# Will this change to a Trainium2 kernel pass its check?

The kernel runs 3 model parts in a row (siglip, confl, internlm) on the 8 cores of one Trainium2 chip. It is written with Tile and Bass and kept as a source tree under src/, which a build step joins into one file. The check builds it, runs it in the instruction-level simulator with the race detector on, and compares the outputs with a reference. The source before the change passes.

## The change

~~~diff
--- a/src/common/consts.py
+++ b/src/common/consts.py
@@ -1,6 +1,7 @@
 from concourse import mybir
 ALU = mybir.AluOpType
 AX = mybir.AxisListType
+EPS = (1e-06, 1e-05)
 def make(nc, a, s):
     p, v = nc.gpsimd, nc.vector
     ident, sel, gsum, selg, perm, fold = (a[n] for n in ("ident", "sel", "gsum", "selg", "perm", "fold"))
@@ -9,6 +10,10 @@
     p.affine_select(ident[:, :], ident[:, :], [[-1, 128]], ALU.is_equal, 0.0, base=0, channel_multiplier=1).then_inc(s.con_pool, 1)
     v.memset(sel[:, :, :], 0.0)
     v.memset(a["ones"][:, :], 1.0)
+    v.memset(a["ones1"][:, :], 1.0)
+    v.memset(a["eps"][:, :, 0:1], 0.0)
+    for i, eps in enumerate(EPS):
+        v.memset(a["eps"][:, i, 1:2], eps)
     v.wait_ge(s.con_pool, 1)
     v.drain()
     v.tensor_copy(a["ident32"][:, :], ident[:, :])
--- a/src/common/own.py
+++ b/src/common/own.py
@@ -1,7 +1,7 @@
 from concourse import mybir
 from src.common import exchange
 from src.common.exchange import ARRIVE
-from src.common.rsqrt import rsqrt
+from src.common.rsqrt import rsqrt1
 ALU = mybir.AluOpType
 BANK = 5
 BIAS = (0, 1, 4, 5, 6, 7)
@@ -13,12 +13,15 @@
     return (a["selh"], a["selgh"]) if k in DIRECT[h] and k in HALVED else (a["sel"], a["selg"])
 def stat(a, h):
     return a.bank[BANK + h][:, 500:502]
+def epsilon(nc, a, h, k):
+    nc.tensor.matmul(stat(a, h), a["ones1"][:, :], a["eps"][:, k > 0, :], start=True, stop=False, skip_group_check=True)
 def seed(nc, a, s, h, k, W):
     t, ps, direct = nc.tensor, a.f32(BANK + h, W), k in DIRECT[h]
     t.wait_ge(s.own_dve[h], 2 * k + 2)
     t.wait_ge(s.own_act[h], sum(j < k for j in DIRECT[h]))
     if direct:
         t.matmul(ps, a["ident32"][:, :], a["xown"][:, h, 0:W], start=True, stop=False, skip_group_check=True)
+    epsilon(nc, a, h, k)
     t.matmul(ps, ones(a, h, k)[1][:, :], a["brow"][:, BIAS[k], 0:W], start=not direct, stop=False, skip_group_check=True)
 def total(nc, a, s, h, k, W):
     t, ps, recv, sel = nc.tensor, a.f32(BANK + h, W), a[f"recv{h}"], ones(a, h, k)[0]
@@ -46,17 +49,15 @@
     v.scalar_tensor_tensor(mv[:, 1:2], mv[:, 0:1], mv[:, 0:1], mv[:, 1:2], ALU.mult, ALU.add).then_inc(s.own_dve[h], 1)
 def average(nc, a, s, h, k):
     nc.tensor.wait_ge(s.own_dve[h], 2 * k + 3)
-    nc.tensor.matmul(stat(a, h), a["gsum"][:, :], a["mv"][:, h, :], start=True, stop=True, skip_group_check=True).then_inc(s.own_pe[h], 1)
-def moments(nc, a, s, h, k, eps):
+    nc.tensor.matmul(stat(a, h), a["gsum"][:, :], a["mv"][:, h, :], start=False, stop=True, skip_group_check=True).then_inc(s.own_pe[h], 1)
+def moments(nc, a, s, h, k):
     v, ps, tot = nc.vector, stat(a, h), a["tot"][:, h, :]
     v.wait_ge(s.own_pe[h], 2 * k + 3)
-    v.tensor_scalar(tot[:, 1:2], ps[:, 1:2], eps, None, ALU.add)
-    v.drain()
-    v.scalar_tensor_tensor(tot[:, 2:3], ps[:, 0:1], ps[:, 0:1], tot[:, 1:2], ALU.mult, ALU.subtract)
-    return ps[:, 0:1], rsqrt(v, tot[:, 2:3], a["nw"][:, h, :, 0:1])
-def normalize(nc, a, s, h, k, W, eps, gain, bias):
+    v.tensor_scalar(tot[:, 2:3], ps[:, 0:1], ps[:, 0:1], ps[:, 1:2], ALU.mult, ALU.subtract)
+    return ps[:, 0:1], rsqrt1(v, tot[:, 2:3], a["nw"][:, h, :])
+def normalize(nc, a, s, h, k, W, gain, bias):
     v, xn, tmp = nc.vector, a[f"xn{h}"][:, 0:W], a[f"tmp{h}"][:, 0:W]
-    mean, r = moments(nc, a, s, h, k, eps)
+    mean, r = moments(nc, a, s, h, k)
     v.scalar_tensor_tensor(tmp, place(a, h, k, W), mean, gain, ALU.subtract, ALU.mult)
     v.drain()
     v.scalar_tensor_tensor(xn, tmp, r, bias, ALU.mult, ALU.add)
--- a/src/common/plan.py
+++ b/src/common/plan.py
@@ -14,12 +14,13 @@
 def constants():
     yield chain(0, 2176, ("ident", BF, 128, 128), ("sel", BF, 128, 2, 32), ("gsum", F, 128, 128), ("selg", BF, 4, 128),
                 ("perm", BF, 128, 128), ("fold", F, 128, 32), ("ident32", F, 128, 128), ("junk", F, 128, 8), ("ones", F, 128, 1))
+    yield chain(208352, 208896, ("ones1", F, 1, 128), ("eps", F, 1, 2, 2))
     yield chain(2176, 11072, ("biasA", BF, 128, 9), ("gainA", F, 128, 9), ("vecS", F, 128, 64),
                 ("vecC", F, 128, 64), ("taps", F, 128, 17), ("brow", BF, 4, 8, 288), ("qkvb", F, 128, 6))
 def owner():
     both = lambda name, dtype, n: ((name + "0", dtype, 128, n), (name + "1", dtype, 128, n))
     yield chain(11072, 22528, ("xown", F, 128, 2, 288), *both("xn", BF, 288), *both("tmp", F, 288),
-                *both("hsend", BF, 288), ("st", F, 128, 2, 6), ("mv", F, 128, 2, 2), ("tot", F, 128, 2, 4), ("nw", F, 128, 2, 2, 4),
+                *both("hsend", BF, 288), ("st", F, 128, 2, 6), ("mv", F, 128, 2, 2), ("tot", F, 128, 2, 4), ("nw", F, 128, 2, 8),
                 *both("y0_", BF, 288), *both("y1_", BF, 256), ("y2", BF, 128, 256),
                 ("selh", BF, 128, 2, 32), ("selgh", BF, 4, 128))
 def exchange():
--- a/src/common/rsqrt.py
+++ b/src/common/rsqrt.py
@@ -1,19 +1,29 @@
 from concourse import mybir
+from concourse.dve_ops import TENSOR_TENSOR_REDUCE
 ALU = mybir.AluOpType
 I32 = mybir.dt.int32
 MAGIC, STEPS = 1593770737, (1.6214944486454441, 1.889883464723885)
+def guess(v, y, nx):
+    v.drain()
+    v.tensor_scalar(y.bitcast(I32), nx.bitcast(I32), -0.5, float(MAGIC - (1 << 30)), ALU.mult, ALU.add)
+def rsqrt1(v, nx, w):
+    y, p, t, u, r = (w[:, i : i + 1] for i in range(5))
+    guess(v, y, nx)
+    v.drain()
+    v.custom_op(TENSOR_TENSOR_REDUCE, out=p, in0=y, in1=y, s0=STEPS[0], s1=nx, accum_out=t)
+    v.drain()
+    v.custom_op(TENSOR_TENSOR_REDUCE, out=r, in0=t, in1=t, s0=STEPS[1], s1=p, accum_out=u)
+    v.drain()
+    v.tensor_scalar(r, y, t, u, ALU.mult, ALU.mult)
+    return r
 def rsqrt(v, nx, w):
     y, a = w[:, 0, :], w[:, 1, :]
-    v.drain()
-    v.tensor_scalar(y.bitcast(I32), nx.bitcast(I32), -0.5, float(MAGIC - (1 << 30)), ALU.mult, ALU.add)
+    guess(v, y, nx)
     for step in STEPS:
         v.drain()
-        if y.shape[1] == 1:
-            v.scalar_tensor_tensor(a, y, y, nx, ALU.mult, ALU.mult)
-        else:
-            v.tensor_tensor(a, y, y, ALU.mult)
-            v.drain()
-            v.tensor_tensor(a, a, nx, ALU.mult)
+        v.tensor_tensor(a, y, y, ALU.mult)
+        v.drain()
+        v.tensor_tensor(a, a, nx, ALU.mult)
         v.drain()
         v.scalar_tensor_tensor(y, a, step, y, ALU.add, ALU.mult)
     return y
--- a/src/confl/chain.py
+++ b/src/confl/chain.py
@@ -1,5 +1,5 @@
 from src.common import own
-from src.confl.config import EPS, W
+from src.confl.config import W
 MOVES = ((0, 0, 256, 0, 0), (1, 0, 32, 0, 256), (1, 32, 224, 1, 0), (2, 0, 64, 1, 224), (2, 64, 192, 2, 0), (3, 0, 96, 2, 192), (3, 96, 160, 3, 0))
 def collect(nc, a, s, h, k, factor, seeded=False):
     seeded or own.seed(nc, a, s, h, k, W)
@@ -24,10 +24,10 @@
     return a["normL"][:, 2 * n, :], a["normL"][:, 2 * n + 1, :]
 def settle(nc, a, s, h, k, n):
     own.average(nc, a, s, h, k)
-    own.normalize(nc, a, s, h, k, W, EPS, *norm(a, n))
+    own.normalize(nc, a, s, h, k, W, *norm(a, n))
 def final(nc, a, s, h, k):
     v, x, tmp, (gain, bias) = nc.vector, own.place(a, h, k, W), a[f"tmp{h}"][:, 0:W], norm(a, 4)
-    mean, r = own.moments(nc, a, s, h, k, EPS)
+    mean, r = own.moments(nc, a, s, h, k)
     v.scalar_tensor_tensor(tmp, x, mean, gain, own.ALU.subtract, own.ALU.mult)
     v.drain()
     v.scalar_tensor_tensor(a[f"y1_{h}"][:, :], tmp, r, bias, own.ALU.mult, own.ALU.add).then_inc(s.y_dve, 1)
--- a/src/internlm/spread.py
+++ b/src/internlm/spread.py
@@ -1,6 +1,6 @@
 from concourse import mybir
 from src.common import exchange
-from src.common.rsqrt import rsqrt
+from src.common.rsqrt import rsqrt1
 from src.internlm.config import EPS
 ALU = mybir.AluOpType
 BANK = 6
@@ -16,7 +16,7 @@
     v, tot, xn = nc.vector, a["tot"][:, 1, :], a["xn1"][:, 0:256]
     v.wait_ge(s.il_pe, 1)
     v.tensor_scalar(tot[:, 1:2], a.f32(BANK, 1), -1.0 / 256, -EPS, ALU.mult, ALU.add)
-    r = rsqrt(v, tot[:, 1:2], a["nw"][:, 1, :, 0:1])
+    r = rsqrt1(v, tot[:, 1:2], a["nw"][:, 1, :])
     v.drain()
     v.tensor_scalar(xn, a["y1_1"][:, :], r, None, ALU.mult)
     v.drain()
--- a/src/prologue.py
+++ b/src/prologue.py
@@ -29,8 +29,8 @@
 def weights(nc, a, s, stream, ins, rows):
     cplan.norm_rows(nc, s, ins, rows)
     nc.sync.wait_ge(s.gat[1], ARRIVE)
+    splan.load_rows(nc, a, s, stream, ins)
     splan.load_rest(nc, a, s, stream, ins)
-    splan.load_rows(nc, a, s, stream, ins)
     cplan.load(nc, a, stream, ins)
     cplan.norms(nc, a, s, rows)
 def later(nc, a, s, stream, ins):
--- a/src/schedule.py
+++ b/src/schedule.py
@@ -30,7 +30,6 @@
     warm(nc, a, 5, 4)
     schain.settle(nc, a, s, 0)
     own.launch(nc, a, s, 0, 0, 288)
-    cplan.load_gated(nc, a, s, ins, pid)
     schain.collect(nc, a, s, 1)
     warm(nc, a, 4, 4)
     schain.settle(nc, a, s, 1)
@@ -38,6 +37,7 @@
     warm(nc, a, 7, 4)
     up_bias = a["vecS"][:, vs.col["b_up"] : vs.col["b_up"] + 4], S("b_up_t")
     sff.up(nc, a, s, stream, 0, up_bias, {})
+    cplan.load_gated(nc, a, s, ins, pid)
     tables.loaded(nc, s, stream)
     tables.expand(nc, a, s, stream, a["taps"])
     cqkv.clear(nc, a, s)
--- a/src/siglip/attn.py
+++ b/src/siglip/attn.py
@@ -8,12 +8,10 @@
     mix = lambda hd, h: a["mixT"][0:DH, hd, h * 256 : h * 256 + 256]
     for sem in (s.qk_dve, s.qk_act, s.v_act, s.v_dve):
         nc.tensor.wait_ge(sem, 2)
-    for load in (plan.BO, plan.BD):
-        nc.tensor.wait_ge(*stream.at(load))
-    nc.vector.wait_ge(s.norm_in, 128)
     half0 = project(nc, a, s, stream, 0)
     attention.run(nc, a, s, 0, q, k, v, mix, lambda hd: a["qkvb"][0:DH, 4 + hd : 5 + hd], DH, 0, 5, {8: half0[0:3], 9: half0[3:6]})
     mlp.down(project(nc, a, s, stream, 1), {})
+    chain.loaded(nc, s, stream)
     chain.collect(nc, a, s, 0)
 def project(nc, a, s, stream, h):
     lhs = lambda m, u: a["mixT"][:, m, h * 256 + u * 128 : h * 256 + u * 128 + 128]
--- a/src/siglip/chain.py
+++ b/src/siglip/chain.py
@@ -1,10 +1,15 @@
 from src.common import own
-from src.siglip.config import EPS, W
+from src.siglip import plan
+from src.siglip.config import W
+def loaded(nc, s, stream):
+    for load in (plan.BO, plan.BD):
+        nc.tensor.wait_ge(*stream.at(load))
+    nc.vector.wait_ge(s.norm_in, 128)
 def collect(nc, a, s, h):
     own.seed(nc, a, s, h, 0, W)
     own.total(nc, a, s, h, 0, W)
     own.update(nc, a, s, h, 0, W)
 def settle(nc, a, s, h):
     own.average(nc, a, s, h, 0)
-    own.normalize(nc, a, s, h, 0, W, EPS, a["normS"][:, 0, :], a["normS"][:, 1, :])
+    own.normalize(nc, a, s, h, 0, W, a["normS"][:, 0, :], a["normS"][:, 1, :])
 
--- a/src/siglip/config.py
+++ b/src/siglip/config.py
@@ -1,5 +1,5 @@
 D, K, W = 1152, 9, 288
 DH, HEADS, QKV = 72, 2, 144
-SCALE, EPS = 0.11785113, 1e-06
+SCALE = 0.11785113
 FF = [128, 128, 128, 128, 26]
 
--- a/src/siglip/entry.py
+++ b/src/siglip/entry.py
@@ -1,6 +1,6 @@
 from concourse import bass, mybir
 from src.common import own
-from src.siglip.config import EPS, W
+from src.siglip.config import W
 ALU = mybir.AluOpType
 def load(nc, a, s, ins, pid):
     for t in range(4):
@@ -11,12 +11,13 @@
     nc.tensor.wait_ge(s.res_in[h], 32)
     for g in range(4):
         i = nc.tensor.matmul(a.f32(h, W)[32 * g : 32 * g + 32, :], a["ident"][r, r], a["x64"][r, W * g : W * g + W], start=True, stop=True, skip_group_check=True)
+    own.epsilon(nc, a, h, -1)
     i.then_inc(s.res_pe, 1)
     nc.vector.wait_ge(s.res_pe, h + 1)
     own.rows(nc, a, s, h, a.f32(h, W))
 def settle(nc, a, s, h):
     v = nc.vector
-    mean, r = own.moments(nc, a, s, h, -1, EPS)
+    mean, r = own.moments(nc, a, s, h, -1)
     v.drain()
     v.tensor_scalar(a[f"xn{h}"][:, :], a.f32(h, W), mean, r, ALU.subtract, ALU.mult)
     own.turn(nc, a, s, h, W)
~~~

## Review

The diff moves constants, loads and waits and adds ones1 and eps at bytes 208352 to 208896 in src/common/plan.py. The question is how chain checks sizes and whether the other chains leave the bytes from 208352 free.

~~~text
$ cat -n src/common/plan.py | sed -n '1,75p'
1	from concourse import mybir
2	BF, F = mybir.dt.bfloat16, mybir.dt.float32
3	SLAB = 208896
4	def chain(o, end, *items):
5	    out = {}
6	    for name, dtype, *shape in items:
7	        n = 4 if dtype == F else 2
8	        for s in shape[1:]:
9	            n *= s
10	        out[name] = (o, shape, dtype)
11	        o += -(-n // 32) * 32
12	    assert o <= end, (items[0][0], o, end)
13	    return out
14	def constants():
15	    yield chain(0, 2176, ("ident", BF, 128, 128), ("sel", BF, 128, 2, 32), ("gsum", F, 128, 128), ("selg", BF, 4, 128),
16	                ("perm", BF, 128, 128), ("fold", F, 128, 32), ("ident32", F, 128, 128), ("junk", F, 128, 8), ("ones", F, 128, 1))
17	    yield chain(2176, 11072, ("biasA", BF, 128, 9), ("gainA", F, 128, 9), ("vecS", F, 128, 64),
18	                ("vecC", F, 128, 64), ("taps", F, 128, 17), ("brow", BF, 4, 8, 288), ("qkvb", F, 128, 6))
19	def owner():
20	    both = lambda name, dtype, n: ((name + "0", dtype, 128, n), (name + "1", dtype, 128, n))
21	    yield chain(11072, 22528, ("xown", F, 128, 2, 288), *both("xn", BF, 288), *both("tmp", F, 288),
22	                *both("hsend", BF, 288), ("st", F, 128, 2, 6), ("mv", F, 128, 2, 2), ("tot", F, 128, 2, 4), ("nw", F, 128, 2, 2, 4),
23	                *both("y0_", BF, 288), *both("y1_", BF, 256), ("y2", BF, 128, 256),
24	                ("selh", BF, 128, 2, 32), ("selgh", BF, 4, 128))
25	def exchange():
26	    both = lambda name, *shape: ((name + "0", BF, *shape), (name + "1", BF, *shape))
27	    yield chain(22528, 55296, *both("hall", 128, 8, 288), *both("part", 128, 2, 1152), *both("recv", 128, 2, 1152), *both("hid", 128, 5, 256))
28	    yield chain(50176, 55296, ("y2all", BF, 128, 8, 256))
29	    yield chain(31744, 40960, ("h1", BF, 128, 9, 512))
30	    yield chain(50176, 55296, ("x64", BF, 64, 1152))
31	def scratch():
32	    yield chain(55296, 67776, ("qT", BF, 128, 2, 512), ("kT", BF, 128, 2, 512), ("V", BF, 128, 4, 144), ("P", BF, 128, 3, 512),
33	                ("PT", BF, 128, 2, 512), ("mixT", BF, 128, 2, 512), ("sm", F, 128, 4, 4))
34	    yield chain(55296, 67776, ("rowS", BF, 1, 5632))
35	    yield chain(67776, 86272, ("cs", BF, 128, 2, 4, 32), ("cexp", BF, 128, 8, 128), ("cosT", BF, 128, 512), ("sinT", BF, 128, 512),
36	                ("swap", BF, 128, 128), ("diag", BF, 128, 15, 128), ("uT", BF, 128, 526), ("qraw", BF, 128, 512), ("kraw", BF, 128, 512),
37	                ("vraw", BF, 128, 2, 256), ("rt", F, 128, 2, 256), ("sig", F, 128, 2, 256), ("cst", F, 128, 4, 6), ("cmv", F, 128, 4, 2),
38	                ("csq", F, 128, 2, 4), ("ctot", F, 128, 2, 4), ("cstall", F, 128, 8, 8), ("cn", BF, 128, 4, 128))
39	    yield chain(68288, 70336, ("inverse", BF, 128, 3, 128))
40	    yield chain(67776, 86272, ("it1", F, 128, 256), ("it2", F, 128, 128), ("rot", F, 128, 128), ("prod", F, 128, 256), ("vT", BF, 128, 128),
41	                ("vN", BF, 128, 128), ("qI", BF, 128, 128, 2), ("sT", F, 128, 256), ("im", F, 128, 4), ("isum", F, 128, 8),
42	                ("iP", F, 128, 2, 128), ("iPb", BF, 128, 2, 128), ("idiag", BF, 128, 2, 128), ("iPT", BF, 128, 128, 2), ("mixI", BF, 128, 256))
43	def weights():
44	    yield chain(86272, 94464, ("normS", BF, 128, 2, 288), ("normL", BF, 128, 10, 256))
45	    yield chain(94880, 128480, ("sw_qkv", BF, 128, 3, 9, 144), ("sw_o", BF, 128, 2, 1152), ("sw_up", BF, 128, 9, 538), ("sw_down", BF, 128, 5, 1152))
46	    yield chain(94464, 102656, ("v0", BF, 128, 32, 128))
47	    yield chain(102656, 110848, ("v1", BF, 128, 32, 128))
48	    yield chain(112096, 128480, ("v2", BF, 128, 32, 128), ("v3", BF, 128, 32, 128))
49	    yield chain(128480, 175584, ("cw_f1up", BF, 128, 8, 512), ("cw_f1down", BF, 128, 4, 1024), ("cw_qkv", BF, 128, 3, 8, 128), ("cw_o", BF, 128, 1, 1024),
50	                ("cw_pw1", BF, 128, 2, 8, 128), ("cw_pw2", BF, 128, 1, 1024), ("cw_f2up", BF, 128, 8, 512), ("cw_f2down", BF, 128, 4, 1024))
51	    yield chain(128480, 144864, ("iw_qkv", BF, 128, 16, 512))
52	    yield chain(144864, 153056, ("iw_o", BF, 128, 2, 2048))
53	    yield chain(175584, SLAB, ("kTc", BF, 128, 128, 128))
54	    yield chain(191968, 208352, ("rowT", BF, 1, 2048), ("sg_qkv", BF, 128, 3, 9, 144))
55	    yield chain(175584, 191968, ("rowC", BF, 1, 4096))
56	def tables():
57	    for part in (constants, owner, exchange, scratch, weights):
58	        yield from part()
~~~

In src/common/plan.py kTc ends at 175584 + 128 * 128 * 2 = 208352, and ones1 with 512 bytes plus eps padded to 32 ends at 208896, so that chain passes line 12 and avoids kTc. The question is what orders stat of bank 5 + h in src/common/own.py.

~~~text
$ cat -n src/common/own.py | sed -n '1,80p'
1	from concourse import mybir
2	from src.common import exchange
3	from src.common.exchange import ARRIVE
4	from src.common.rsqrt import rsqrt
5	ALU = mybir.AluOpType
6	BANK = 5
7	BIAS = (0, 1, 4, 5, 6, 7)
8	DIRECT = ((3, 4), (2, 3, 4, 5))
9	HALVED = (2, 5)
10	def place(a, h, k, W):
11	    return a.f32(BANK + h, W) if k in DIRECT[h] else a["xown"][:, h, 0:W]
12	def ones(a, h, k):
13	    return (a["selh"], a["selgh"]) if k in DIRECT[h] and k in HALVED else (a["sel"], a["selg"])
14	def stat(a, h):
15	    return a.bank[BANK + h][:, 500:502]
16	def seed(nc, a, s, h, k, W):
17	    t, ps, direct = nc.tensor, a.f32(BANK + h, W), k in DIRECT[h]
18	    t.wait_ge(s.own_dve[h], 2 * k + 2)
19	    t.wait_ge(s.own_act[h], sum(j < k for j in DIRECT[h]))
20	    if direct:
21	        t.matmul(ps, a["ident32"][:, :], a["xown"][:, h, 0:W], start=True, stop=False, skip_group_check=True)
22	    t.matmul(ps, ones(a, h, k)[1][:, :], a["brow"][:, BIAS[k], 0:W], start=not direct, stop=False, skip_group_check=True)
23	def total(nc, a, s, h, k, W):
24	    t, ps, recv, sel = nc.tensor, a.f32(BANK + h, W), a[f"recv{h}"], ones(a, h, k)[0]
25	    for u in range(2):
26	        t.wait_ge(s.sct[h][u], ARRIVE * (k + 1))
27	        for g in range(4):
28	            i = t.matmul(ps[32 * g : 32 * g + 32, :], sel[:, u, :], recv[:, u, g * W : g * W + W], start=False, stop=u == 1, skip_group_check=True)
29	    i.then_inc(s.own_pe[h], 1)
30	def add(nc, a, s, h, k, W, factor):
31	    v, x = nc.vector, a["xown"][:, h, 0:W]
32	    v.drain()
33	    v.wait_ge(s.own_pe[h], 2 * k + 2)
34	    if k not in DIRECT[h]:
35	        v.scalar_tensor_tensor(x, a.f32(BANK + h, W), factor, x, ALU.mult, ALU.add)
36	        v.drain()
37	def update(nc, a, s, h, k, W, factor=1.0):
38	    add(nc, a, s, h, k, W, factor)
39	    rows(nc, a, s, h, place(a, h, k, W))
40	def rows(nc, a, s, h, x):
41	    v, st, mv = nc.vector, a["st"][:, h, :], a["mv"][:, h, :]
42	    v.bn_stats(st, x)
43	    v.drain()
44	    v.bn_aggr(mv, st)
45	    v.drain()
46	    v.scalar_tensor_tensor(mv[:, 1:2], mv[:, 0:1], mv[:, 0:1], mv[:, 1:2], ALU.mult, ALU.add).then_inc(s.own_dve[h], 1)
47	def average(nc, a, s, h, k):
48	    nc.tensor.wait_ge(s.own_dve[h], 2 * k + 3)
49	    nc.tensor.matmul(stat(a, h), a["gsum"][:, :], a["mv"][:, h, :], start=True, stop=True, skip_group_check=True).then_inc(s.own_pe[h], 1)
50	def moments(nc, a, s, h, k, eps):
51	    v, ps, tot = nc.vector, stat(a, h), a["tot"][:, h, :]
52	    v.wait_ge(s.own_pe[h], 2 * k + 3)
53	    v.tensor_scalar(tot[:, 1:2], ps[:, 1:2], eps, None, ALU.add)
54	    v.drain()
55	    v.scalar_tensor_tensor(tot[:, 2:3], ps[:, 0:1], ps[:, 0:1], tot[:, 1:2], ALU.mult, ALU.subtract)
56	    return ps[:, 0:1], rsqrt(v, tot[:, 2:3], a["nw"][:, h, :, 0:1])
57	def normalize(nc, a, s, h, k, W, eps, gain, bias):
58	    v, xn, tmp = nc.vector, a[f"xn{h}"][:, 0:W], a[f"tmp{h}"][:, 0:W]
59	    mean, r = moments(nc, a, s, h, k, eps)
60	    v.scalar_tensor_tensor(tmp, place(a, h, k, W), mean, gain, ALU.subtract, ALU.mult)
61	    v.drain()
62	    v.scalar_tensor_tensor(xn, tmp, r, bias, ALU.mult, ALU.add)
63	    turn(nc, a, s, h, W)
64	def turn(nc, a, s, h, W):
65	    v, xn, K = nc.vector, a[f"xn{h}"][:, 0:W], W // 32
66	    v.drain()
67	    v.transpose(a[f"hsend{h}"][:, 0:W].rearrange("p (c t) -> p c t", c=K), xn.rearrange("p (q c) -> p c q", c=K)).then_inc(s.own_dve[h], 1)
68	def save(nc, a, s, h, k, W):
69	    nc.scalar.wait_ge(s.own_dve[h], 2 * k + 4)
70	    nc.scalar.copy(a["xown"][:, h, 0:W], place(a, h, k, W)).then_inc(s.own_act[h], 1)
71	def launch(nc, a, s, h, k, W, hold=True):
72	    nc.gpsimd.wait_ge(s.own_dve[h], 2 * k + 4)
73	    exchange.gather(nc, s, a[f"hall{h}"][:, :, 0:W], a[f"hsend{h}"][:, 0:W], s.gat[h])
74	    if hold:
75	        nc.gpsimd.wait_ge(s.gat[h], ARRIVE * (k + 2))
~~~

In src/common/own.py, line 22 starts the sums unless k is in DIRECT. The question here is which lines of src/ use banks, warm-ups or f32 views, since epsilon now leaves a value in stat until average.

~~~text
$ grep -rnE 'warm\(|f32\(|bank\[|BANK|a\.bf\(|own\.(seed|total|average|moments|update|rows|turn|stat|place|normalize)\(' src
src/prologue.py:23:    ps = a.f32(7, vs.w)
src/prologue.py:66:    ps = a.f32(7, vs.w)
src/prologue.py:71:        ps = a.f32((2, 4)[i], vec.w)
src/schedule.py:30:    warm(nc, a, 5, 4)
src/schedule.py:35:    warm(nc, a, 4, 4)
src/schedule.py:38:    warm(nc, a, 7, 4)
src/schedule.py:49:    warm(nc, a, 3, 4)
src/schedule.py:57:    warm(nc, a, 4, 0)
src/schedule.py:61:    own.seed(nc, a, s, 1, 2, 256)
src/schedule.py:63:    warm(nc, a, 5, 4)
src/schedule.py:67:    warm(nc, a, 12, 5)
src/schedule.py:87:    warm(nc, a, 5, 2)
src/schedule.py:89:    warm(nc, a, 4, 2)
src/schedule.py:101:        own.seed(nc, a, s, h, 4, 256)
src/schedule.py:112:    warm(nc, a, 5, 2)
src/schedule.py:119:    own.seed(nc, a, s, 1, 5, 256)
src/schedule.py:122:        own.average(nc, a, s, 1, 5)
src/schedule.py:135:    warm(nc, a, 20, 0)
src/schedule.py:141:    scores.cached(nc, a, s, lambda: (own.seed(nc, a, s, 0, 5, 256), own.total(nc, a, s, 0, 5, 256)))
src/schedule.py:143:    own.rows(nc, a, s, 0, own.place(a, 0, 5, 256))
src/schedule.py:149:    own.average(nc, a, s, 0, 5)
src/internlm/mix.py:6:    t, ps = nc.tensor, a.f32(7, 256)
src/internlm/mix.py:26:            x = t.matmul(a.f32(bank), a["mixI"][:, g * 128 : g * 128 + 128], a["iw_o"][:, g, cols], start=g == 0, stop=g == 1)
src/internlm/mix.py:30:        (eng.tensor_copy if n % 2 else eng.copy)(part[:, cols], a.f32(bank)).then_inc(sem, 1)
src/internlm/mix.py:39:    t, ps, recv, y2 = nc.tensor, a.f32(6, 256), flat(a["recv1"]), a["y2"]
src/internlm/spread.py:6:BANK = 6
src/internlm/spread.py:14:    nc.tensor.matmul(a.f32(BANK, 1), a["gsum"][:, :], a["mv"][:, 1, 0:1], start=True, stop=True).then_inc(s.il_pe, 1)
src/internlm/spread.py:18:    v.tensor_scalar(tot[:, 1:2], a.f32(BANK, 1), -1.0 / 256, -EPS, ALU.mult, ALU.add)
src/internlm/scores.py:8:    t, ps = nc.tensor, a.f32(2, 256)
src/internlm/scores.py:27:        x = t.transpose(a.f32(3, 256)[:, g * 128 : g * 128 + 128], a["sT"][:, g * 128 : g * 128 + 128], a["ident32"][:, :])
src/internlm/scores.py:31:    return a.bank[1][:, 256:258]
src/internlm/scores.py:33:    v, sc = a.f32(3, 256).rearrange("p (g s) -> p g s", g=2), nc.scalar
src/internlm/qkv.py:29:            x = t.matmul(a.bank[bank][:, lo : lo + B], w, tokens.tile(a["hall1"], c, 1), start=c == 0, stop=c == K - 1)
src/internlm/qkv.py:32:    nc.scalar.copy(a["vT"][:, :], a.f32(7, B)).then_inc(s.il_act, 1)
src/internlm/qkv.py:46:    turn(nc, a, by_group(a.f32(0, 2 * B)), by_group(a["it1"][:, :]), q).then_inc(s.il_dve, 1)
src/internlm/qkv.py:48:    turn(nc, a, a.f32(1, B), a["it2"][:, 0:B], a["rot"][:, :])
src/common/warm.py:1:def warm(nc, a, n, bank):
src/common/warm.py:4:        nc.tensor.matmul(a.f32(bank), a["ident"][:, :], zeros, start=True, stop=True, skip_group_check=True)
src/common/arena.py:5:BANKS = 8
src/common/arena.py:12:        self.bank = [nc.alloc_psum_tensor(f"bank{i}", [128, 512], F32) for i in range(BANKS)]
(101 lines in all)
~~~

The question here is what lib/concourse holds on TENSOR_TENSOR_REDUCE, the custom operation that rsqrt1 newly uses.

~~~text
$ grep -rnE 'TENSOR_TENSOR_REDUCE|def custom_op|def _custom' lib/concourse
(library or docs, not printed)
~~~

The question here is what docs/ say of the start flag of a matmul, as epsilon starts a group inside a bank where another group is open.

~~~text
$ grep -rnE 'start=|start flag|zero region|accumulat.*bank|bank.*accumulat|skip_group_check' docs
(library or docs, not printed)
~~~

The docs grep pointed to docs/trainium-docs/memories/02-psum.md lines 105 to 173. The question is whether a start on columns 500:502 clears the written bits of the residual product in the same bank.

~~~text
$ cat -n docs/trainium-docs/memories/02-psum.md | sed -n '122,174p'
(library or docs, not printed)
~~~

Page 02-psum.md gives the answer: a product with start=True clears the written bits of its 2 KiB bank in the 32-partition quadrants it writes, a later start=False product replaces an element whose bit is clear, and with the group check skipped a sum lost this way brings no error in the simulator. The lib grep pointed to lib/concourse/dve_ops.py line 54, where the definition of the plain reduce begins. The question is whether s0 is the initial value of the sum and s1 the scale, as rsqrt1 assumes.

~~~text
$ cat -n lib/concourse/dve_ops.py | sed -n '30,84p'
(library or docs, not printed)
~~~

In dve_ops.py the sum starts at c0 and each product is scaled by c1, likely the values given as s0 and s1. The question is which destinations and semaphores the loads of src/siglip/plan.py use.

~~~text
$ cat -n src/siglip/plan.py | sed -n '1,60p'
1	from src.common.vectors import spread
2	from src.siglip.config import DH
3	WQ, WK, WV, BO, BD, UP, DOWN, DOWN_T, WO = range(9)
4	FIRST = 2
5	def vectors(vec, ins):
6	    g = lambda n: ins[f"siglip_{n}"]
7	    for n in ("b_a", "g_a"):
8	        vec.add(n, g(n), 9)
9	    for n in ("b_q", "b_k", "b_v"):
10	        vec.add(n, g(n), 1, 2)
11	    vec.add("b_up", g("b_up")[0:512], 4)
12	    vec.add("b_up_t", g("b_up")[512:538])
13	def rows(w, k):
14	    return w.rearrange("(p c) n -> p c n", c=k)
15	def load(nc, a, stream, ins):
16	    g = lambda n: ins[f"siglip_{n}"]
17	    for i, n in enumerate(("w_q", "w_k", "w_v")):
18	        stream.load(nc.scalar, WQ + i, a["sw_qkv"][:, i, :, :], rows(g(n), 9))
19	def load_rows(nc, a, s, stream, ins):
20	    g = lambda n: ins[f"siglip_{n}"]
21	    for i, n in ((BO, "b_o"), (BD, "b_down")):
22	        stream.load(nc.sync, i, a["brow"][:, i - BO, :], g(n).rearrange("(g w) -> g w", g=4))
23	    for i, n in enumerate(("g_m", "b_m")):
24	        spread(nc.sync, a["normS"][:, i, :], g(n), s.norm_in)
25	def load_rest(nc, a, s, stream, ins):
26	    g = lambda n: ins[f"siglip_{n}"]
27	    put = lambda i, out, in_: stream.load(nc.sync, i, out, in_)
28	    put(UP, a["sw_up"][:, :, :], rows(g("w_up"), 9))
29	    put(DOWN, a["sw_down"][:, 0:4, :], rows(g("w_down")[0:512, :], 4))
30	    put(DOWN_T, a["sw_down"][0:26, 4, :], g("w_down")[512:538, :])
31	    nc.sync.wait_ge(s.zero, 1)
32	    put(WO, a["sw_o"][0:DH, :, :], g("w_o").rearrange("(h p) n -> p h n", p=DH))
~~~

The grep of src/ shows own.seed at lines 61, 101 and 119 of src/schedule.py for direct k. The question is whether seeds with k in DIRECT lead to an output.

~~~text
$ cat -n src/schedule.py | sed -n '80,159p'
80	    got(1, 3, 1.0, True)
81	    go(1, 3, 2)
82	    out(1, 3)
83	    key(2)
84	    keep(1, 3)
85	    nc.tensor.wait_ge(s.dn_act, 28)
86	    nc.tensor.wait_ge(s.dn_dve, 12)
87	    warm(nc, a, 5, 2)
88	    conv.glu(nc, a, s, stream, 0, 5, C1)
89	    warm(nc, a, 4, 2)
90	    conv.glu(nc, a, s, stream, 1, 5, C1)
91	    table(nc, a, ACT.Silu, 4)
92	    nc.tensor.wait_ge(s.kt_act, 6)
93	    conv.taps(nc, a, s)
94	    iqkv.angles(nc, a)
95	    for c in (3, 4):
96	        keys.chunk(nc, a, s, stream, c, (2, 3))
97	    conv.norm(nc, a, s, C1)
98	    nc.tensor.wait_ge(s.kt_act, 10)
99	    for j, h in enumerate((1, 0)):
100	        conv.project(nc, a, s, stream, h, (40 + 4 * j, 28 + 2 * j, 12 + 2 * j), {})
101	        own.seed(nc, a, s, h, 4, 256)
102	    nc.tensor.wait_ge(s.cv_dve, 4)
103	    for h in (1, 0):
104	        got(h, 4, 1.0, True)
105	        go(h, 4, 3)
106	        out(h, 4)
107	        for c in (5, 6) if h else ():
108	            key(c)
109	        keep(h, 4)
110	    nc.tensor.wait_ge(s.dn_act, 32)
111	    nc.tensor.wait_ge(s.dn_dve, 16)
112	    warm(nc, a, 5, 2)
113	    up2 = lambda j, h, hooks: ff.up(nc, a, s, stream, h, "f2", 18 + 4 * j, 6, C("b_f2up"), cplan.F2UP, hooks)
114	    down2 = lambda j, h, hooks, later=None: ff.down(nc, a, s, stream, h, "f2", 18 + 4 * j, (48 + 4 * j, 32 + 4 * j, 16), cplan.F2DOWN, hooks, later)
115	    for t in range(2):
116	        iqkv.fold(nc, a, s, stream, C(f"ilm_g{t}"), t)
117	    up2(0, 1, {})
118	    down2(0, 1, {})
119	    own.seed(nc, a, s, 1, 5, 256)
120	    up2(1, 0, {3: lambda: got(1, 5, 0.5, True)})
121	    def last_norm():
122	        own.average(nc, a, s, 1, 5)
123	        chain.final(nc, a, s, 1, 5)
124	        spread.square(nc, a, s)
125	    def last_spread():
126	        spread.average(nc, a, s, 13)
127	        spread.normalize(nc, a, s)
128	    rest = []
129	    down2(1, 0, {0: last_norm, 2: last_spread}, rest)
130	    spread.launch(nc, a, s)
131	    nc.gpsimd.wait_ge(s.gat[1], 112)
132	    for send in rest:
133	        send()
134	    key(7)
135	    warm(nc, a, 20, 0)
136	def tail(nc, a, s, full):
137	    outputs.send(nc, s, full[2], a["y1_1"][:, :], 0, s.yout1)
138	    table(nc, a, ACT.Exp, 5)
139	    iqkv.project(nc, a, s, 7)
140	    iqkv.rotate(nc, a, s)
141	    scores.cached(nc, a, s, lambda: (own.seed(nc, a, s, 0, 5, 256), own.total(nc, a, s, 0, 5, 256)))
142	    scores.softmax(nc, a, s, lambda: own.add(nc, a, s, 0, 5, 256, 0.5))
143	    own.rows(nc, a, s, 0, own.place(a, 0, 5, 256))
144	    nc.sync.wait_ge(s.yout0, 16 * 8)
145	    nc.sync.wait_ge(s.il_pe, 8)
146	    nc.sync.nop().then_inc(s.fin, 1)
147	    nc.scalar.wait_ge(s.yout1, 16 * 4)
148	    nc.scalar.nop().then_inc(s.fin1, 1)
149	    own.average(nc, a, s, 0, 5)
150	    chain.final(nc, a, s, 0, 5)
151	def run(tc, ins, outs):
152	    nc = tc.nc
153	    ins = {n: t[(slice(None),) * len(t.shape)] for n, t in ins.items()}
154	    a = Arena(nc, plan.SLAB)
155	    for table in plan.tables():
156	        a.place(table)
157	    s, stream = Sems(tc), Stream(tc)
158	    vs, vc, vt = vectors.Vectors(), vectors.Vectors(), vectors.Vectors()
159	    rows = (outs[0], outs[1][0:256, :], outs[1][256:512, :])
~~~

schedule.py lines 80 to 150 settle direct k. The diff moves load_rows ahead of the wait for zero in src/siglip/plan.py. The question is which lines raise or wait for zero and pw_in.

~~~text
$ grep -rnE 's\.zero|con_dve|pw_in|res_pe|plan\.(UP|DOWN|DOWN_T)\b|entry\.|own\.settle|weights\(|prologue\.' src
src/prologue.py:9:    entry.load(nc, a, s, ins, pid)
src/prologue.py:22:    nc.tensor.wait_ge(s.con_dve, 1)
src/prologue.py:29:def weights(nc, a, s, stream, ins, rows):
src/prologue.py:56:    iplan.weights(nc, a, stream, ins, range(1))
src/prologue.py:59:    iplan.weights(nc, a, stream, ins, range(1, 3))
src/schedule.py:164:        pid = prologue.first(nc, a, s, stream, ins, vs, vc, vt)
src/schedule.py:165:        start.run(nc, a, s, stream, a["vecS"][:, vs.col["b_q"] :], lambda: prologue.columns(nc, a, s, vs, vt, vc))
src/schedule.py:166:        prologue.weights(nc, a, s, stream, ins, norms[:, :])
src/schedule.py:167:        prologue.later(nc, a, s, stream, ins)
src/internlm/plan.py:20:def weights(nc, a, stream, ins, which):
src/common/consts.py:28:    v.tensor_scalar(a["selgh"][:, :], selg[:, :], 0.5, None, ALU.mult).then_inc(s.con_dve, 1)
src/common/plan.py:43:def weights():
src/common/sems.py:2:at_c at_v at_x con_pool con_dve col_dve fin fin1 fin2 fin3 pw_in
src/common/sems.py:4:v_act v_dve res_pe h1_act h1_dve vec_in cst_dve vec_pe vec_dve rot_pe rot_dve
src/confl/plan.py:38:        nc.scalar.dma_start(out=a["cw_pw1"][:, i, :, :], in_=src).then_inc(s.pw_in, 16)
src/confl/conv.py:15:    t.wait_ge(s.pw_in, 32)
src/siglip/ff.py:9:    mlp.up(nc, a, s, h, 5 * h, K, w, FF, ACT.Gelu_apprx_tanh, lambda m: bias[0][:, m : m + 1] if m < 4 else bias[1][:, 0:1], 2, stream.at(plan.UP), hooks)
src/siglip/ff.py:13:    nc.tensor.wait_ge(*stream.at(plan.DOWN_T))
src/siglip/ff.py:14:    mlp.down(mlp.steps(nc, a, s, h, (12 + 6 * h, 4 + 6 * h, 8), D, lhs, FF, a["sw_down"], ready, stream.at(plan.DOWN)), hooks)
src/siglip/start.py:7:        entry.statistics(nc, a, s, h)
src/siglip/start.py:11:        entry.settle(nc, a, s, h)
src/siglip/start.py:19:    entry.residual(nc, a)
src/siglip/plan.py:31:    nc.sync.wait_ge(s.zero, 1)
src/siglip/qkv.py:12:    x.then_inc(s.zero, 1)
src/siglip/qkv.py:51:        eng.wait_ge(s.zero, 1)
src/siglip/entry.py:14:    i.then_inc(s.res_pe, 1)
src/siglip/entry.py:15:    nc.vector.wait_ge(s.res_pe, h + 1)
~~~

The question is whether src/confl/chain.py loads x into the bank by any other path, which would keep the residual after the lost bits.

~~~text
$ cat -n src/confl/chain.py | sed -n '1,40p'
1	from src.common import own
2	from src.confl.config import EPS, W
3	MOVES = ((0, 0, 256, 0, 0), (1, 0, 32, 0, 256), (1, 32, 224, 1, 0), (2, 0, 64, 1, 224), (2, 64, 192, 2, 0), (3, 0, 96, 2, 192), (3, 96, 160, 3, 0))
4	def collect(nc, a, s, h, k, factor, seeded=False):
5	    seeded or own.seed(nc, a, s, h, k, W)
6	    own.total(nc, a, s, h, k, W)
7	    own.update(nc, a, s, h, k, W, factor)
8	def handover(nc, a, s, h, k, Ws):
9	    v, t, x, y, ps = nc.vector, nc.tensor, a["xown"][:, h, :], a[f"y0_{h}"], a.f32(own.BANK + h, Ws)
10	    own.seed(nc, a, s, h, k, Ws)
11	    own.total(nc, a, s, h, k, Ws)
12	    v.drain()
13	    v.wait_ge(s.own_pe[h], 2 * k + 2)
14	    v.tensor_tensor(y[:, :], ps, x[:, 0:Ws], own.ALU.add).then_inc(s.y_dve, 1)
15	    t.wait_ge(s.y_dve, h + 1)
16	    for g, lo, n, src, first in MOVES:
17	        i = t.matmul(ps[32 * g : 32 * g + 32, lo : lo + n], a["ident"][:, 32 * src : 32 * src + 32], y[:, first : first + n], start=True, stop=True, skip_group_check=True)
18	    i.then_inc(s.hand_pe, 1)
19	    v.wait_ge(s.hand_pe, h + 1)
20	    v.tensor_copy(x[:, 0:W], ps[:, 0:W])
21	    v.drain()
22	    own.rows(nc, a, s, h, x[:, 0:W])
23	def norm(a, n):
24	    return a["normL"][:, 2 * n, :], a["normL"][:, 2 * n + 1, :]
25	def settle(nc, a, s, h, k, n):
26	    own.average(nc, a, s, h, k)
27	    own.normalize(nc, a, s, h, k, W, EPS, *norm(a, n))
28	def final(nc, a, s, h, k):
29	    v, x, tmp, (gain, bias) = nc.vector, own.place(a, h, k, W), a[f"tmp{h}"][:, 0:W], norm(a, 4)
30	    mean, r = own.moments(nc, a, s, h, k, EPS)
31	    v.scalar_tensor_tensor(tmp, x, mean, gain, own.ALU.subtract, own.ALU.mult)
32	    v.drain()
33	    v.scalar_tensor_tensor(a[f"y1_{h}"][:, :], tmp, r, bias, own.ALU.mult, own.ALU.add).then_inc(s.y_dve, 1)
~~~

The question is what the clear in src/siglip/qkv.py writes before zero, which load_rows no longer waits for.

~~~text
$ cat -n src/siglip/qkv.py | sed -n '1,60p'
1	from concourse import mybir
2	from src.common import tokens
3	from src.common.exchange import ARRIVE
4	from src.siglip import plan
5	from src.siglip.config import DH, HEADS, K, QKV, SCALE
6	ALU = mybir.AluOpType
7	ACT = mybir.ActivationFunctionType
8	BANKS = (4, 7, 5, 6)
9	def clear(nc, a, s):
10	    for n in ("sw_o", "qT", "kT", "mixT"):
11	        x = nc.gpsimd.memset(a[n][64:128, :, :], 0.0)
12	    x.then_inc(s.zero, 1)
13	FOLD = 3
14	def fold(nc, a, s, stream, part):
15	    t, w, ps, bias = nc.tensor, a["sw_qkv"], a.f32(FOLD, 6), a["biasA"]
16	    t.wait_ge(s.col_dve, 1)
17	    t.wait_ge(*stream.at(plan.WQ + part))
18	    for hd in range(HEADS):
19	        out = ps[0:DH, 2 * part + hd : 2 * part + hd + 1]
20	        for c in range(K):
21	            x = t.matmul(out, w[:, part, c, hd * DH : hd * DH + DH], bias[:, c : c + 1], start=c == 0, stop=c == K - 1, skip_group_check=True)
22	    part == 2 and x.then_inc(s.fold_pe, 1)
23	def scale(nc, a, s, stream, i):
24	    nc.vector.wait_ge(*stream.at(plan.WQ + i))
25	    gain = a["gainA"][:, :].unsqueeze(2).broadcast_to([128, K, QKV])
26	    nc.vector.tensor_tensor(a["sg_qkv"][:, i, :, :], a["sw_qkv"][:, i, :, :], gain, ALU.mult).then_inc(s.fold_w, 1)
27	def scale_k(nc, a, s, stream):
28	    nc.scalar.wait_ge(s.col_dve, 1)
29	    nc.scalar.wait_ge(*stream.at(plan.WK))
30	    for c in range(K):
31	        x = nc.scalar.activation(a["sg_qkv"][:, 1, c, :], a["sw_qkv"][:, 1, c, :], ACT.Copy, scale=a["gainA"][:, c : c + 1])
32	    x.then_inc(s.fold_k, 1)
33	def biases(nc, a, s, cols):
34	    nc.vector.wait_ge(s.fold_pe, 1)
35	    nc.vector.tensor_tensor(a["qkvb"][0:DH, :], a.f32(FOLD, 6)[0:DH, :], cols[0:DH, 0:6], ALU.add).then_inc(s.fold_dve, 1)
36	def keys(nc, a, s, h):
37	    t, hall, w = nc.tensor, a[f"hall{h}"], a["sg_qkv"]
38	    t.wait_ge(s.gat[h], ARRIVE)
39	    for g in range(4):
40	        i, hd = g // 2, g % 2
41	        t.wait_ge(*((s.fold_w, 1), (s.fold_k, 1))[i])
42	        if g == 3 and h == 0:
43	            t.wait_ge(s.own_dve[1], 2)
44	        ps = a.f32(BANKS[g])[0:DH, h * 256 : h * 256 + 256]
45	        for c in range(K):
46	            x = t.matmul(ps, w[:, i, c, hd * DH : hd * DH + DH], tokens.half(hall, c), start=c == 0, stop=c == K - 1, skip_group_check=True)
47	        x.then_inc(s.qk_pe, 1)
48	def keep(nc, a, s):
49	    nc.vector.wait_ge(s.fold_dve, 1)
50	    for eng in (nc.vector, nc.scalar, nc.tensor):
51	        eng.wait_ge(s.zero, 1)
52	    for g in range(4):
53	        i, hd = g // 2, g % 2
54	        ps, b = a.f32(BANKS[g])[0:DH, :], a["qkvb"][0:DH, g : g + 1]
55	        if i:
56	            nc.scalar.wait_ge(s.fold_dve, 1)
57	            nc.scalar.wait_ge(s.qk_pe, 5 + g)
58	            nc.scalar.activation(a["kT"][0:DH, hd, :], ps, ACT.Identity, bias=b).then_inc(s.qk_act, 1)
59	        else:
60	            nc.vector.wait_ge(s.qk_pe, 5 + g)
~~~

The last results showed that clear writes sw_o, qT, kT and mixT, neither brow nor normS, and that the schedule seeds k in DIRECT. The question is whether the run ends in wrong outputs, as the cleared bits of bank 5 + h suggest.

## Verdict

1. The change puts epsilon, a product with start=True on columns 500:502 of bank 5 + h, inside seed, and lets average add to it.
2. Before, lines 21 and 22 of src/common/own.py kept one start per seed: the ident32 product loads xown when k is in DIRECT, and the brow product adds.
3. The page 02-psum.md says that a start clears the written bits of the whole 2 KiB bank in the 32-partition quadrants it writes, and the next start=False product replaces an element whose bit is clear. The simulator follows this, and under skip_group_check a sum lost this way brings no message.
4. Direct k, (3, 4) and (2, 3, 4, 5): epsilon clears the bits of the residual, brow overwrites it, and update, normalize and save take the sum without xown. Other k: the later start clears the bits of stat, so average overwrites and epsilon is lost.
5. Memory: kTc ends at 208352, and ones1 and eps end at 208896; closed.
6. TENSOR_TENSOR_REDUCE scales each product by s1 and adds the products to s0, as rsqrt1 needs.
7. load_rows ahead of zero: clear writes sw_o, qT, kT and mixT, not brow or normS. BO, BD and norm_in are awaited before collect; conv.py line 15 waits for pw_in.
8. Open with small weight: custom_op was not read. The lost residual weighs most: finite, wrong outputs.

Forecast: wrong values.

## The check

~~~text
tile_stack_siglip_confl_internlm.py: 41 modules, 1512 lines
Relative error of output 0 in the simulator: 3.649e-03
Relative error of output 1 in the simulator: 1.320e+00
Relative error of output 2 in the simulator: 1.364e+00
E   AssertionError: relative error 1.319676e+00 > 2e-2 in output 1
E   assert 1.3196762704767162 < 0.02
1 failed
~~~

## Finding the cause

The run failed in outputs 1 and 2 with relative errors of 1.320 and 1.364, as the lost bits would give. The question is whether src/confl/attn.py starts other products in bank 5 + h between the seed at line 18 and the average.

~~~text
$ cat -n src/confl/attn.py | sed -n '1,40p'
1	from src.common import attention, mlp, own
2	from src.confl import chain, plan
3	from src.confl.config import D, DH, W
4	def run(nc, a, s, stream, n, outs, pieces, k0):
5	    nc.tensor.wait_ge(s.rot_dve, 7)
6	    nc.tensor.wait_ge(s.rot_act, 4)
7	    rows = lambda hd: slice(64 * hd, 64 * hd + 64)
8	    q = lambda hd, t: a["qT"][:, hd, t * 128 : t * 128 + 128]
9	    k = lambda hd: a["kT"][:, 0, :]
10	    v = lambda c, hd: a["V"][:, c, hd * DH : hd * DH + DH]
11	    mix = lambda hd, h: a["mixT"][rows(hd), 0, h * 256 : h * 256 + 256]
12	    out = lambda h: project(nc, a, s, stream, h, outs, tuple(x + 2 * h * y for x, y in zip(pieces, (2, 1, 1))))
13	    half0 = out(0)
14	    rest = lambda: nc.tensor.wait_ge(s.rot_dve, 8)
15	    attention.run(nc, a, s, n, q, k, v, mix, lambda hd: 0.0, DH, 64, 5, {0: [rest], 8: half0[0:2], 9: half0[2:4]})
16	    mlp.down(out(1), {})
17	    for h in range(2):
18	        own.seed(nc, a, s, h, k0, W)
19	    chain.collect(nc, a, s, 0, k0, 1.0, True)
20	def project(nc, a, s, stream, h, outs, pieces):
21	    lhs = lambda m, u: a["mixT"][:, 0, h * 256 + u * 128 : h * 256 + u * 128 + 128]
22	    return mlp.steps(nc, a, s, h, pieces, D, lhs, [128], a["cw_o"], [(s.at_x, outs + 2 * h + 2)], stream.at(plan.WO), (1, 3))
~~~

Line 141 of the schedule seeds k = 5 for h = 0 inside scores.cached, and the question is which banks src/internlm/scores.py starts between that seed and the average at line 149.

~~~text
$ cat -n src/internlm/scores.py | sed -n '1,60p'
1	from concourse import mybir
2	from src.internlm.config import B, SCALE
3	ALU = mybir.AluOpType
4	ACT = mybir.ActivationFunctionType
5	AX = mybir.AxisListType
6	LATE = 96
7	def cached(nc, a, s, hook):
8	    t, ps = nc.tensor, a.f32(2, 256)
9	    out = ps.rearrange("p (g b) -> p b g", g=2)
10	    t.wait_ge(s.il_dve, 2)
11	    for b in range(B):
12	        if b == LATE:
13	            t.wait_ge(s.il_dve, 3)
14	            for g in range(2):
15	                x = t.matmul(fresh(a)[:, g : g + 1], a["prod"][:, g * B : g * B + B], a["ones"][:, 0:1], start=True, stop=True, skip_group_check=True)
16	            x.then_inc(s.il_pe, 1)
17	        x = t.matmul(out[:, b, :], a["kTc"][:, b, :], a["qI"][:, b, :], start=b == 0, stop=b == B - 1, skip_group_check=True)
18	    x.then_inc(s.il_pe, 1)
19	    nc.scalar.wait_ge(s.il_pe, 6)
20	    nc.scalar.copy(a["sT"][:, :], ps).then_inc(s.il_act, 1)
21	    t.wait_ge(s.il_act, 1)
22	    t.transpose(a.b16(6, B), a["vT"][:, :], a["ident"][:, :]).then_inc(s.il_pe, 1)
23	    nc.scalar.wait_ge(s.il_pe, 7)
24	    nc.scalar.copy(a["vN"][:, :], a.b16(6, B)).then_inc(s.il_act, 1)
25	    t.wait_ge(s.il_act, 2)
26	    for g in range(2):
27	        x = t.transpose(a.f32(3, 256)[:, g * 128 : g * 128 + 128], a["sT"][:, g * 128 : g * 128 + 128], a["ident32"][:, :])
28	    x.then_inc(s.il_pe, 1)
29	    hook()
30	def fresh(a):
31	    return a.bank[1][:, 256:258]
32	def softmax(nc, a, s, gap):
33	    v, sc = a.f32(3, 256).rearrange("p (g s) -> p g s", g=2), nc.scalar
34	    d, m, sn, t = nc.vector, a["im"], fresh(a), a["isum"]
35	    d.wait_ge(s.il_pe, 8)
36	    d.tensor_reduce(m[:, 0:2], v, AX.X, ALU.max)
37	    d.drain()
38	    d.tensor_tensor(m[:, 0:2], m[:, 0:2], sn, ALU.max)
39	    d.drain()
40	    d.tensor_scalar(m[:, 2:4], m[:, 0:2], -SCALE, None, ALU.mult).then_inc(s.il_dve, 1)
41	    sc.wait_ge(s.il_dve, 4)
42	    for g in range(2):
43	        sc.activation(a["iP"][:, g, :], v[:, g, :], ACT.Exp, bias=m[:, 2 + g : 3 + g], scale=SCALE, accum_out=t[:, g : g + 1])
44	        x = sc.activation(t[:, 2 + g : 3 + g], sn[:, g : g + 1], ACT.Exp, bias=m[:, 2 + g : 3 + g], scale=SCALE)
45	    x.then_inc(s.il_act, 1)
46	    gap()
47	    d.wait_ge(s.il_act, 4)
48	    d.tensor_tensor(t[:, 4:6], t[:, 0:2], t[:, 2:4], ALU.add)
49	    d.drain()
50	    d.reciprocal(t[:, 6:8], t[:, 4:6])
51	    d.drain()
52	    for g in range(2):
53	        x = d.tensor_scalar(a["iPb"][:, g, :], a["iP"][:, g, :], t[:, 6 + g : 7 + g], None, ALU.mult)
54	    x.then_inc(s.il_dve, 1)
55	    for g in range(2):
56	        d.tensor_scalar(a["idiag"][:, g, :], a["ident"][:, :], t[:, 2 + g : 3 + g], t[:, 6 + g : 7 + g], ALU.mult, ALU.mult)
57	    nc.tensor.wait_ge(s.il_dve, 5)
58	    pt = a.b16(4, 256)
59	    for g in range(2):
60	        x = nc.tensor.transpose(pt[:, g * 128 : g * 128 + 128], a["iPb"][:, g, :], a["ident"][:, :])
~~~

The question is which banks src/confl names in conv, qkv and ff, since a start there in bank 5 or 6 between seed and average would clear the bits of stat.

~~~text
$ grep -rnE 'a\.f32|a\.b16|a\.bank|start=' src/confl
src/confl/chain.py:9:    v, t, x, y, ps = nc.vector, nc.tensor, a["xown"][:, h, :], a[f"y0_{h}"], a.f32(own.BANK + h, Ws)
src/confl/chain.py:17:        i = t.matmul(ps[32 * g : 32 * g + 32, lo : lo + n], a["ident"][:, 32 * src : 32 * src + 32], y[:, first : first + n], start=True, stop=True, skip_group_check=True)
src/confl/tables.py:26:        x = t.transpose(a.b16(7)[:, n * 128 : n * 128 + 128], a["cexp"][:, n, :], a["ident"][:, :])
src/confl/tables.py:30:        x = v.tensor_copy(dst[:, :].rearrange("e (p t) -> e t p", t=4), a.b16(7)[:, 512 * i : 512 * i + 512].rearrange("e (t p) -> e t p", t=4))
src/confl/conv.py:18:            x = t.matmul(a.f32(GLU[h][i], 256), w[:, i, c, :], tokens.half(hall, c), start=c == 0, stop=c == K - 1)
src/confl/conv.py:21:    nc.scalar.activation(a["sig"][:, h, :], a.f32(GLU[h][1], 256), ACT.Sigmoid, bias=vec("b_gate")).then_inc(s.glu_act, 1)
src/confl/conv.py:24:    nc.vector.scalar_tensor_tensor(a["uT"][:, 7 + 256 * h : 263 + 256 * h], a.f32(GLU[h][0], 256), vec("b_u"), a["sig"][:, h, :], ALU.add, ALU.mult).then_inc(s.glu_dve, 1)
src/confl/conv.py:30:            x = p.matmul(a.f32(CV[t], 128), a["uT"][:, t * 128 + j : t * 128 + j + 128], a["diag"][:, j, :], start=j == 0, stop=j == TAPS - 1)
src/confl/conv.py:33:        v.bn_stats(a["cst"][:, t, :], a.f32(CV[t], 128))
src/confl/conv.py:57:        v.tensor_scalar(a["cn"][:, t, :], a.f32(CV[t], 128), tot[:, 0, t : t + 1], rs[:, t : t + 1], ALU.subtract, ALU.mult).then_inc(s.cv_dve, 1)
src/confl/conv.py:59:        nc.tensor.transpose(a.b16(5 + h, 256)[:, (t % 2) * 128 : (t % 2) * 128 + 128], a["cn"][:, t, :], a["ident"][:, :]).then_inc(s.cv_tr, 1)
src/confl/conv.py:62:            nc.scalar.activation(a["mixT"][:, 0, h * 256 : h * 256 + 256], a.b16(5 + h, 256), ACT.Silu, bias=vec("b_dw"), scale=vec("g_dw")).then_inc(s.cv_act, 1)
src/confl/qkv.py:19:            x = t.matmul(a.f32(ACC[i], 256), w[:, i, c, :], tokens.half(hall, c), start=c == 0, stop=c == K - 1)
src/confl/qkv.py:25:            v.tensor_scalar(raw[:, cols], a.f32(ACC[i], 256), vec("b_k" if i else "b_q"), 1.0 if i else SCALE, ALU.add, ALU.mult).then_inc(s.rot_dve, 1)
src/confl/qkv.py:28:            nc.scalar.activation(a["vraw"][:, h, :], a.f32(ACC[2], 256), ACT.Identity, bias=vec("b_v")).then_inc(s.rot_act, 1)
src/confl/qkv.py:33:        t.matmul(a.f32(SWAP[i], 256), a["swap"][:, :], (a["qraw"], a["kraw"])[i][:, cols], start=True, stop=True).then_inc(s.rot_pe, 1)
src/confl/qkv.py:36:        x = t.transpose(a.b16(VT, 256)[:, u * 128 : u * 128 + 128], a["vraw"][:, h, u * 128 : u * 128 + 128], a["ident"][:, :])
src/confl/qkv.py:48:        v.tensor_tensor(t1, a.f32(SWAP[i], 256), a["sinT"][:, cols], ALU.mult)
src/confl/qkv.py:57:    nc.scalar.copy(a["V"][:, 2 * h : 2 * h + 2, 0:128], a.b16(VT, 256).rearrange("p (u e) -> p u e", u=2)).then_inc(s.rot_act, 1)
~~~

src/confl/attn.py seeds after its products, and src/internlm/scores.py ends the bank 6 transpose before its hook. conv.py line 59 transposes into bank 5 + h. The question is which numbers stand behind the names GLU, CV, ACC, SWAP, VT and which other banks src/ names.

~~~text
$ grep -rnE '^(GLU|CV|ACC|SWAP|VT|BANKS?|PV|SCORES|FOLD)|^[A-Z, ]+ = .*[(0-9]+|b16\([0-9]' src
src/schedule.py:18:BF = mybir.dt.bfloat16
src/schedule.py:20:    S, C = (lambda n: a["vecS"][:, vs.col[n] :]), (lambda n: a["vecC"][:, vc.col[n] :])
src/internlm/config.py:1:B = 128
src/internlm/config.py:2:K = 8
src/internlm/config.py:3:SCALE, EPS = 0.088388348, 1e-06
src/internlm/spread.py:6:BANK = 6
src/internlm/plan.py:1:KEY = range(40, 48)
src/internlm/plan.py:2:VAL = {first: 50 + first for first in (0, 2, 3, 4, 6)}
src/internlm/plan.py:3:W = range(60, 66)
src/internlm/plan.py:4:WO = 66
src/internlm/plan.py:5:KB, KQ, VB = 16, 8, 32
src/internlm/scores.py:6:LATE = 96
src/internlm/scores.py:22:    t.transpose(a.b16(6, B), a["vT"][:, :], a["ident"][:, :]).then_inc(s.il_pe, 1)
src/internlm/scores.py:24:    nc.scalar.copy(a["vN"][:, :], a.b16(6, B)).then_inc(s.il_act, 1)
src/internlm/scores.py:58:    pt = a.b16(4, 256)
src/internlm/qkv.py:7:OUT = ((0, 0), (0, B), (1, 0), (7, 0))
src/internlm/qkv.py:8:HALF = (slice(0, 64), slice(64, 128))
src/internlm/keys.py:2:GROUP = 8
src/common/arena.py:4:SIZE = {BF16: 2, F32: 4}
src/common/arena.py:5:BANKS = 8
src/common/split.py:1:ALL = ("core_a", "core_b", "hbm")
src/common/split.py:2:COLS = """siglip_w_q siglip_w_k siglip_w_v siglip_w_up confl_w_f1up confl_w_q confl_w_k confl_w_v confl_taps
src/common/split.py:4:ROWS = """siglip_w_o siglip_w_down confl_w_f1down confl_w_o confl_w_pw2 confl_w_f2down internlm_w_o""".split()
src/common/split.py:5:VECS = """siglip_b_q siglip_b_k siglip_b_v siglip_b_up confl_b_f1up confl_b_q confl_b_k confl_b_v confl_g_dw
src/common/stream.py:1:RING = 16
src/common/consts.py:4:EPS = (1e-06, 1e-05)
src/common/plan.py:2:BF, F = mybir.dt.bfloat16, mybir.dt.float32
src/common/plan.py:3:SLAB = 208896
src/common/vectors.py:29:    W = out.shape[1]
src/common/own.py:6:BANK = 5
src/common/own.py:7:BIAS = (0, 1, 4, 5, 6, 7)
src/common/own.py:8:DIRECT = ((3, 4), (2, 3, 4, 5))
src/common/own.py:9:HALVED = (2, 5)
src/common/attention.py:6:COMBOS = 8
src/common/attention.py:7:SCORES = (0, 1, 3)
src/common/attention.py:8:PV = ((2, 2), (4, 7))
src/common/exchange.py:1:ARRIVE = 16
src/common/sems.py:9:REMOTE = ["gat0", "gat1", "sct00", "sct01", "sct10", "sct11", "conv", "yout0", "yout1", "yout2", "last", "free", "hello"]
src/common/rsqrt.py:5:MAGIC, STEPS = 1593770737, (1.6214944486454441, 1.889883464723885)
src/confl/chain.py:3:MOVES = ((0, 0, 256, 0, 0), (1, 0, 32, 0, 256), (1, 32, 224, 1, 0), (2, 0, 64, 1, 224), (2, 64, 192, 2, 0), (3, 0, 96, 2, 192), (3, 96, 160, 3, 0))
(67 lines in all)
~~~

The changed src/common/own.py holds epsilon. The question is the exact text of epsilon, seed and average as they now stand, so that a patch can start the bank once.

~~~text
$ cat -n src/common/own.py | sed -n '12,62p'
12	def ones(a, h, k):
13	    return (a["selh"], a["selgh"]) if k in DIRECT[h] and k in HALVED else (a["sel"], a["selg"])
14	def stat(a, h):
15	    return a.bank[BANK + h][:, 500:502]
16	def epsilon(nc, a, h, k):
17	    nc.tensor.matmul(stat(a, h), a["ones1"][:, :], a["eps"][:, k > 0, :], start=True, stop=False, skip_group_check=True)
18	def seed(nc, a, s, h, k, W):
19	    t, ps, direct = nc.tensor, a.f32(BANK + h, W), k in DIRECT[h]
20	    t.wait_ge(s.own_dve[h], 2 * k + 2)
21	    t.wait_ge(s.own_act[h], sum(j < k for j in DIRECT[h]))
22	    if direct:
23	        t.matmul(ps, a["ident32"][:, :], a["xown"][:, h, 0:W], start=True, stop=False, skip_group_check=True)
24	    epsilon(nc, a, h, k)
25	    t.matmul(ps, ones(a, h, k)[1][:, :], a["brow"][:, BIAS[k], 0:W], start=not direct, stop=False, skip_group_check=True)
26	def total(nc, a, s, h, k, W):
27	    t, ps, recv, sel = nc.tensor, a.f32(BANK + h, W), a[f"recv{h}"], ones(a, h, k)[0]
28	    for u in range(2):
29	        t.wait_ge(s.sct[h][u], ARRIVE * (k + 1))
30	        for g in range(4):
31	            i = t.matmul(ps[32 * g : 32 * g + 32, :], sel[:, u, :], recv[:, u, g * W : g * W + W], start=False, stop=u == 1, skip_group_check=True)
32	    i.then_inc(s.own_pe[h], 1)
33	def add(nc, a, s, h, k, W, factor):
34	    v, x = nc.vector, a["xown"][:, h, 0:W]
35	    v.drain()
36	    v.wait_ge(s.own_pe[h], 2 * k + 2)
37	    if k not in DIRECT[h]:
38	        v.scalar_tensor_tensor(x, a.f32(BANK + h, W), factor, x, ALU.mult, ALU.add)
39	        v.drain()
40	def update(nc, a, s, h, k, W, factor=1.0):
41	    add(nc, a, s, h, k, W, factor)
42	    rows(nc, a, s, h, place(a, h, k, W))
43	def rows(nc, a, s, h, x):
44	    v, st, mv = nc.vector, a["st"][:, h, :], a["mv"][:, h, :]
45	    v.bn_stats(st, x)
46	    v.drain()
47	    v.bn_aggr(mv, st)
48	    v.drain()
49	    v.scalar_tensor_tensor(mv[:, 1:2], mv[:, 0:1], mv[:, 0:1], mv[:, 1:2], ALU.mult, ALU.add).then_inc(s.own_dve[h], 1)
50	def average(nc, a, s, h, k):
51	    nc.tensor.wait_ge(s.own_dve[h], 2 * k + 3)
52	    nc.tensor.matmul(stat(a, h), a["gsum"][:, :], a["mv"][:, h, :], start=False, stop=True, skip_group_check=True).then_inc(s.own_pe[h], 1)
53	def moments(nc, a, s, h, k):
54	    v, ps, tot = nc.vector, stat(a, h), a["tot"][:, h, :]
55	    v.wait_ge(s.own_pe[h], 2 * k + 3)
56	    v.tensor_scalar(tot[:, 2:3], ps[:, 0:1], ps[:, 0:1], ps[:, 1:2], ALU.mult, ALU.subtract)
57	    return ps[:, 0:1], rsqrt1(v, tot[:, 2:3], a["nw"][:, h, :])
58	def normalize(nc, a, s, h, k, W, gain, bias):
59	    v, xn, tmp = nc.vector, a[f"xn{h}"][:, 0:W], a[f"tmp{h}"][:, 0:W]
60	    mean, r = moments(nc, a, s, h, k)
61	    v.scalar_tensor_tensor(tmp, place(a, h, k, W), mean, gain, ALU.subtract, ALU.mult)
62	    v.drain()
~~~

scores.py ended at line 60 of the part printed, with a transpose into bank 4. The question is whether the rest of softmax starts a product in bank 5 before the average for k = 5, h = 0.

~~~text
$ cat -n src/internlm/scores.py | sed -n '57,80p'
57	    nc.tensor.wait_ge(s.il_dve, 5)
58	    pt = a.b16(4, 256)
59	    for g in range(2):
60	        x = nc.tensor.transpose(pt[:, g * 128 : g * 128 + 128], a["iPb"][:, g, :], a["ident"][:, :])
61	    x.then_inc(s.il_pe, 1)
62	    d.wait_ge(s.il_pe, 9)
63	    d.tensor_copy(a["iPT"][:, :, :], pt.rearrange("p (g b) -> p b g", g=2)).then_inc(s.il_dve, 1)
~~~

The last reads showed that softmax transposes into bank 4 alone in its last lines and that seed calls epsilon between the two products; the banks behind ACC and GLU were not shown. The question is whether one start per seed, and epsilon again after the moves of handover, restores outputs 1 and 2.

The check names a relative error of 1.320 in output 1; output 2 has 1.364 and output 0 only 3.649e-03. In seed of src/common/own.py, line 23 starts bank 5 + h with the residual for direct k, then epsilon at line 17 has start=True on columns 500:502 and clears the written bits of the whole bank. The brow product at line 25 has start=False and overwrites the residual, so the sums of direct k lack xown. For other k line 25 itself starts and clears the bits of stat, so average at line 52 overwrites epsilon. The starts of the moves in handover, src/confl/chain.py, do the same to epsilon for k = 1. The epsilon call that the change put into seed set it off.

~~~diff
--- a/src/common/own.py
+++ b/src/common/own.py
@@ -19,10 +19,10 @@
     t, ps, direct = nc.tensor, a.f32(BANK + h, W), k in DIRECT[h]
     t.wait_ge(s.own_dve[h], 2 * k + 2)
     t.wait_ge(s.own_act[h], sum(j < k for j in DIRECT[h]))
+    epsilon(nc, a, h, k)
     if direct:
-        t.matmul(ps, a["ident32"][:, :], a["xown"][:, h, 0:W], start=True, stop=False, skip_group_check=True)
-    epsilon(nc, a, h, k)
-    t.matmul(ps, ones(a, h, k)[1][:, :], a["brow"][:, BIAS[k], 0:W], start=not direct, stop=False, skip_group_check=True)
+        t.matmul(ps, a["ident32"][:, :], a["xown"][:, h, 0:W], start=False, stop=False, skip_group_check=True)
+    t.matmul(ps, ones(a, h, k)[1][:, :], a["brow"][:, BIAS[k], 0:W], start=False, stop=False, skip_group_check=True)
 def total(nc, a, s, h, k, W):
     t, ps, recv, sel = nc.tensor, a.f32(BANK + h, W), a[f"recv{h}"], ones(a, h, k)[0]
     for u in range(2):
--- a/src/confl/chain.py
+++ b/src/confl/chain.py
@@ -16,6 +16,7 @@
     for g, lo, n, src, first in MOVES:
         i = t.matmul(ps[32 * g : 32 * g + 32, lo : lo + n], a["ident"][:, 32 * src : 32 * src + 32], y[:, first : first + n], start=True, stop=True, skip_group_check=True)
     i.then_inc(s.hand_pe, 1)
+    own.epsilon(nc, a, h, k)
     v.wait_ge(s.hand_pe, h + 1)
     v.tensor_copy(x[:, 0:W], ps[:, 0:W])
     v.drain()
~~~

The check likely passes: epsilon alone starts the bank in seed, the next product overwrites on cleared bits, the later ones add, and average adds to epsilon for each k. The errors of outputs 1 and 2 likely fall below 2e-2.

~~~text
tile_stack_siglip_confl_internlm.py: 41 modules, 1513 lines
E   concourse.bass_interp.WorkerRaceCondition: Worker process crashed during simulation: 2 (exit code 1), 3 (exit code 1), 5 (exit code 1), 6 (exit code 1), 8 (exit code 1)
E   Worker 2 raised bass_rust.PsumBankConflict: PSUM bank conflict (core 1): DVE READ(bank5) and the earlier PE WRITE(bank5) both use PSUM bank 5, partitions 0-31, and nothing orders them: the earlier instruction is PE instruction #528 and engine DVE is only synchronized with PE instructions through #527. Two engines may not access one 2048-byte PSUM bank within the same 32-partition quadrant at the same time, reads included and whether or not their bytes overlap (here partitions 0-127 on PE and 0-127 on DVE): the bank is one single-ported RAM per partition and the hardware does not arbitrate. On trn2 the NEFF runs to completion and NRT reports TRAINIUM_NC_ERROR_TYPE_PSUM_COLLISION (NRT_EXEC_COMPLETED_WITH_ERR, code 1004), a colliding read can return corrupted data and a colliding Activation or DVE write is mostly dropped; measured for every pairing of a PE write, an Activation read or write and a DVE read or write in one block, clean across quadrants and across banks. Order the two with a semaphore wait, or put them on different banks. (neuron-cc's scheduler fences such pairs, in a 
E   Prior Instruction I-1416 :  PE Matmult out=[dt.float32@bank5_set+500:[[512, 128], [1, 2]]] in=[dt.float32@timed_kernel/eps_104_set+2:[[4, 1], [1, 2]], dt.float32@timed_kernel/ones1_103_set:[[128, 1], [1, 128]]] start_tensor_calc=True stop_tensor_calc=False tile_size=(32, 128) tile_position=(0, 0)  layer=timed_kernel
E   Current Instruction I-1418 : DVE TensorCopy wait:S[hand_pe]>=1 out=[dt.float32@timed_kernel/xown_112_set:[[576, 128], [1, 256]]] in=[dt.float32@bank5_set:[[512, 128], [1, 256]]]  layer=timed_kernel
E   Prior WRITE AP: PhysicalAccessPattern(ap=[[512, 128], [1, 2]], offset=500, dtype=dt.float32, dynamic_ap_info=None, memref='bank5', memsetref='bank5_set', shape_register=None, bass_ap=None)
E   Current READ AP: PhysicalAccessPattern(ap=[[512, 128], [1, 256]], offset=0, dtype=dt.float32, dynamic_ap_info=None, memref='bank5', memsetref='bank5_set', shape_register=None, bass_ap=None)
E   Prior Instruction Traceback:
E     File "test_sim_stack_siglip_confl_internlm.py", line 1161, in test_tile_stack_siglip_confl_internlm
E       _rtest()
E     File "test_sim_stack_siglip_confl_internlm.py", line 867, in test_tile_stack_siglip_confl_internlm
E       _ret = tile_stack_siglip_confl_internlm_kernel(tc, ins, outs)
E     File "src/main.py:6, in tile_stack_siglip_confl_internlm_kernel
E       schedule__run(tc, ins, outs)
E     File "src/schedule.py:168, in schedule__run
E       schedule__blocks(nc, a, s, stream, ins, pid, vs, vc, vt, full)
E     File "src/schedule.py:45, in schedule__blocks
E       siglip_ff__up(nc, a, s, stream, 1, up_bias, {3: lambda: take(0), 4: lambda: go(0, 1, 0)})
E     File "src/siglip/ff.py:9, in siglip_ff__up
E       common_mlp__up(nc, a, s, h, 5 * h, siglip_config__K, w, siglip_config__FF, siglip_ff__ACT.Gelu_apprx_tanh, lambda m: bias[0][:, m : m + 1] if m < 4 else bias[1][:, 0:1], 2, stream.at(siglip_plan__UP), hooks)
E     File "src/common/mlp.py:18, in common_mlp__up
E       hooks.get(m, lambda: None)()
E     File "src/schedule.py:45, in <lambda>
E       siglip_ff__up(nc, a, s, stream, 1, up_bias, {3: lambda: take(0), 4: lambda: go(0, 1, 0)})
E     File "src/schedule.py:24, in <lambda>
E       take = lambda h: confl_chain__handover(nc, a, s, h, 1, 288)
E     File "src/confl/chain.py:19, in confl_chain__handover
E       common_own__epsilon(nc, a, h, k)
E     File "src/common/own.py:17, in common_own__epsilon
E       nc.tensor.matmul(common_own__stat(a, h), a["ones1"][:, :], a["eps"][:, k > 0, :], start=True, stop=False, skip_group_check=True)
E   Current Instruction Traceback:
E     File "test_sim_stack_siglip_confl_internlm.py", line 1161, in test_tile_stack_siglip_confl_internlm
E       _rtest()
E     File "test_sim_stack_siglip_confl_internlm.py", line 867, in test_tile_stack_siglip_confl_internlm
E       _ret = tile_stack_siglip_confl_internlm_kernel(tc, ins, outs)
E     File "src/main.py:6, in tile_stack_siglip_confl_internlm_kernel
E       schedule__run(tc, ins, outs)
E     File "src/schedule.py:168, in schedule__run
E       schedule__blocks(nc, a, s, stream, ins, pid, vs, vc, vt, full)
E     File "src/schedule.py:45, in schedule__blocks
E       siglip_ff__up(nc, a, s, stream, 1, up_bias, {3: lambda: take(0), 4: lambda: go(0, 1, 0)})
...
E       take = lambda h: confl_chain__handover(nc, a, s, h, 1, 288)
E     File "src/confl/chain.py:21, in confl_chain__handover
E       v.tensor_copy(x[:, 0:confl_config__W], ps[:, 0:confl_config__W])
E   (The other workers' errors are in this exception's `raised`, and on stderr.)
1 failed
~~~

The last result answers no: the copy of handover reads bank 5 after hand_pe, which the last move raises, while the epsilon product issued after it still writes that bank. The question is whether raising hand_pe from epsilon itself orders the pair.

The message names PsumBankConflict: a vector TensorCopy at line 21 of src/confl/chain.py reads bank 5, columns 0 to 255, after hand_pe of 1, while the earlier tensor product, epsilon at line 19, writes columns 500:502 of the same bank. The vector engine is ordered with tensor instructions through #527, and epsilon is #528. The increment of hand_pe at line 18 hangs on the last move, which comes before epsilon, so nothing orders epsilon and the copy. Two engines may not use one bank and quadrant at once, even on different bytes. The epsilon call which the previous patch put after the increment set it off. The change itself had made average add to an epsilon kept in that bank, through start=False.

~~~diff
--- a/src/common/own.py
+++ b/src/common/own.py
@@ -14,7 +14,7 @@
 def stat(a, h):
     return a.bank[BANK + h][:, 500:502]
 def epsilon(nc, a, h, k):
-    nc.tensor.matmul(stat(a, h), a["ones1"][:, :], a["eps"][:, k > 0, :], start=True, stop=False, skip_group_check=True)
+    return nc.tensor.matmul(stat(a, h), a["ones1"][:, :], a["eps"][:, k > 0, :], start=True, stop=False, skip_group_check=True)
 def seed(nc, a, s, h, k, W):
     t, ps, direct = nc.tensor, a.f32(BANK + h, W), k in DIRECT[h]
     t.wait_ge(s.own_dve[h], 2 * k + 2)
--- a/src/confl/chain.py
+++ b/src/confl/chain.py
@@ -15,8 +15,7 @@
     t.wait_ge(s.y_dve, h + 1)
     for g, lo, n, src, first in MOVES:
         i = t.matmul(ps[32 * g : 32 * g + 32, lo : lo + n], a["ident"][:, 32 * src : 32 * src + 32], y[:, first : first + n], start=True, stop=True, skip_group_check=True)
-    i.then_inc(s.hand_pe, 1)
-    own.epsilon(nc, a, h, k)
+    own.epsilon(nc, a, h, k).then_inc(s.hand_pe, 1)
     v.wait_ge(s.hand_pe, h + 1)
     v.tensor_copy(x[:, 0:W], ps[:, 0:W])
     v.drain()
~~~

The conflict in bank 5 at handover likely goes, as the copy now waits for epsilon, and the tensor engine works in order. The check likely passes with the errors of outputs 1 and 2 below 2e-2.

~~~text
tile_stack_siglip_confl_internlm.py: 41 modules, 1512 lines
Relative error of output 0 in the simulator: 3.650e-03
Relative error of output 1 in the simulator: 4.978e-03
Relative error of output 2 in the simulator: 6.475e-03
1 passed
~~~

The fix was run again with one part left out at a time (lines of the changed kernel):
- src/common/own.py:17: needed; without it: E   AttributeError: 'NoneType' object has no attribute 'then_inc'
- src/common/own.py:22: needed; without it: E   AssertionError: relative error 3.487495e-01 > 2e-2 in output 0
- src/common/own.py:23: needed; without it: E   AssertionError: relative error 1.319689e+00 > 2e-2 in output 1
- src/confl/chain.py:18: not needed, the check passes without it.

What is left of the fix, which passes:

~~~diff
--- a/src/common/own.py
+++ b/src/common/own.py
@@ -14,15 +14,15 @@
 def stat(a, h):
     return a.bank[BANK + h][:, 500:502]
 def epsilon(nc, a, h, k):
-    nc.tensor.matmul(stat(a, h), a["ones1"][:, :], a["eps"][:, k > 0, :], start=True, stop=False, skip_group_check=True)
+    return nc.tensor.matmul(stat(a, h), a["ones1"][:, :], a["eps"][:, k > 0, :], start=True, stop=False, skip_group_check=True)
 def seed(nc, a, s, h, k, W):
     t, ps, direct = nc.tensor, a.f32(BANK + h, W), k in DIRECT[h]
     t.wait_ge(s.own_dve[h], 2 * k + 2)
     t.wait_ge(s.own_act[h], sum(j < k for j in DIRECT[h]))
+    epsilon(nc, a, h, k)
     if direct:
-        t.matmul(ps, a["ident32"][:, :], a["xown"][:, h, 0:W], start=True, stop=False, skip_group_check=True)
-    epsilon(nc, a, h, k)
-    t.matmul(ps, ones(a, h, k)[1][:, :], a["brow"][:, BIAS[k], 0:W], start=not direct, stop=False, skip_group_check=True)
+        t.matmul(ps, a["ident32"][:, :], a["xown"][:, h, 0:W], start=False, stop=False, skip_group_check=True)
+    t.matmul(ps, ones(a, h, k)[1][:, :], a["brow"][:, BIAS[k], 0:W], start=False, stop=False, skip_group_check=True)
 def total(nc, a, s, h, k, W):
     t, ps, recv, sel = nc.tensor, a.f32(BANK + h, W), a[f"recv{h}"], ones(a, h, k)[0]
     for u in range(2):
~~~

## Why

In seed of src/common/own.py the change put epsilon, a start=True product on columns 500:502 of bank 5 + h, between the residual and brow products. On trn2, per 02-psum.md, a start clears the written bits of its 2 KiB bank in the 32-partition quadrants it writes; for direct k, brow with start=False then overwrote the residual. Output 1 failed at 1.320; without the own.py:23 part of the fix, at 1.319689. The runs do not separate the lost residual from the epsilon lost for k = 2 and 5 of h = 0.

The first try slipped in handover: epsilon followed the move that raised hand_pe, so the vector copy's wait did not cover it, a PsumBankConflict in bank 5.

For direct k, outputs 1 and 2 were wrong with a start between residual and brow, and held where seed's only start was the residual or an earlier epsilon.

Read before the verdict: src/common/plan.py:1-75, src/common/own.py:1-80, docs/trainium-docs/memories/02-psum.md:122-174, lib/concourse/dve_ops.py:30-84, src/siglip/plan.py:1-60, src/schedule.py:80-159, src/confl/chain.py:1-40, src/siglip/qkv.py:1-60.
